# Will this change to a Trainium2 kernel pass its check?

The kernel runs 3 model parts in a row (f5, fnetb, gmlpl) on the 8 cores of one Trainium2 chip. It is written with Tile and Bass and kept as a source tree under src/, which a build step joins into one file. The check builds it, runs it in the instruction-level simulator with the race detector on, and compares the outputs with a reference. The source before the change passes.

## The change

~~~diff
--- a/src/common/env.py
+++ b/src/common/env.py
@@ -4,7 +4,7 @@
 class Env:
     def __init__(self, tc, ins, outs, arena):
         self.tc, self.nc, self.ins, self.outs, self.arena = tc, tc.nc, ins, outs, arena
-        self.pid = tc.nc.partition_id()
+        self.pid = tc.nc.sync.partition_id()
         self.consts = self.stream = None
         self.loads, self.w = [], {}
     def enter(self, stage):
--- a/src/common/stream.py
+++ b/src/common/stream.py
@@ -8,8 +8,10 @@
     "bdown": ("bias", 32, 2048, 1024), "bup0": ("bias", 0, 2048, 384), "bup1": ("bias", 0, 2432, 384),
     "bdown0": ("bias", 64, 0, 768), "bdown1": ("bias", 64, 768, 768),
     "bside": ("bias_gm", 0, 0, 384), "bgate": ("bias_gm", 0, 384, 384),
+    **{f"{kind}{sub}": ("norms", 32 * sub, 768 * i, 768) for sub in range(2) for i, kind in enumerate(("ga", "ba", "gb", "bb"))},
+    "g_in": ("norms", 64, 0, 1024), "b_in": ("norms", 64, 1024, 1024), "g_s": ("norms", 64, 2048, 384), "b_s": ("norms", 64, 2432, 384),
 }
-BIAS_BYTES = {"bias": 6144, "bias_gm": 1536}
+BIAS_BYTES = {"bias": 6144, "bias_gm": 1536, "norms": 6144}
 class Stream:
     def __init__(self, env):
         self.env = env
@@ -34,7 +36,8 @@
         tile_name, line, at, width = BIAS_ROWS[name]
         tile = self.env.bias[tile_name]
         view = tile[line:line + 1, at:at + width]
-        self.env.nc.sync.dma_start(view, src.rearrange("(a n) -> a n", a=1))
+        engine = self.env.nc.gpsimd if tile_name == "norms" else self.env.nc.sync
+        engine.dma_start(view, src.rearrange("(a n) -> a n", a=1))
         return Row(tile, view, self.env.consts.ones[line:line + 1, :])
 class Row:
     def __init__(self, tile, view, ones):
@@ -68,9 +71,11 @@
         return self
     def __call__(self, k, col, width):
         return self.tiles[k // self.step][:, k % self.step, col:col + width]
-def packed_row(env, name, key, groups, width):
-    t = env.sb(name, [128, width])
-    row = env.ins[key].rearrange("(g a n) -> g a n", g=groups, a=1).to_broadcast([groups, 128 // groups, width])
-    env.stream.load(t, [(t[:], row)], env.nc.gpsimd)
+def spread_row(env, name, row, groups, bank):
+    width = row.view.shape[1] // groups
+    t, ps, n = env.sb(name, [128, width]), env.ps(f"{name}_ps", bank), 128 // groups
+    for g in range(groups):
+        env.nc.tensor.matmul(ps[n * g:n * g + n, 0:width], row.ones(n), row(width * g, width), start=True, stop=True)
+    env.nc.scalar.copy(t[:], ps[:, 0:width])
     return t
 
--- a/src/f5/layer.py
+++ b/src/f5/layer.py
@@ -75,7 +75,8 @@
             spread(group, which, name, bank)
         warm(env, 1)
     spread(C.LATE, 2, "gate_a", 3)
-    warm(env, 6)
+    fnetb_tables.affine(env, 0, "a", (4, 5))
+    warm(env, 3)
     late = block.run(env, C.LATE, got["late"], w["own"]["late"], gates["late"], columns, w, (0, 1, 2, 3, 3, 7), 2, spread_rest)
     early = block.run(env, C.EARLY, got["early"], w["own"]["early"], gates["early"], columns, w, (4, 5, 6, 6, 6, 0), 0)
     next(late)
--- a/src/fnetb/config.py
+++ b/src/fnetb/config.py
@@ -22,7 +22,7 @@
 ]
 for _s, _m, _end in ((0, "fn0_mix", "f5_early"), (1, "fn1_mix", "gm_mix")):
     PLAN += [(f"uT{_s}", 1536, _m, _m), (f"fn_tmp{_s}", 1536, _m, _m), (f"m_rows{_s}", 1536, _m, _end), (f"m_out{_s}", 768, _m, _m)] + norms.plan(f"ln_a{_s}", G, _m, _m)
-    PLAN += [(f"{_k}_a{_s}", 768, "f5_front", _m) for _k in "gb"] + [(f"{_k}_b{_s}", 384, "f5_front", _end) for _k in "gb"]
+    PLAN += [(f"{_k}_a{_s}", 768, ("f5_att", "fn0_ffn")[_s], _m) for _k in "gb"] + [(f"{_k}_b{_s}", 384, ("fn0_ffn", "fn1_ffn")[_s], _end) for _k in "gb"]
     for _g in (1, 0):
         _a, _b = (("fn0_ffn", "f5_early"), ("fn1_ffn", "gm_mix" if _g == 0 else "fn1_ffn"))[_s]
         _first = "start" if _s == 0 else "fn1_mix"
--- a/src/fnetb/ffn.py
+++ b/src/fnetb/ffn.py
@@ -16,9 +16,9 @@
     norm = norms.Norm(env, f"ln_b{sub}{g}", 4, C.EPS, banks[1], keep_warm)
     norm.measure(ps[:, 0:W])
     norm.root()
-    affine, tmp, out = w[f"aff{sub}"], env.fp(f"{tag}_tmp", [128, W]), env.sb(f"{tag}_out", [128, W])
+    tmp, out = env.fp(f"{tag}_tmp", [128, W]), env.sb(f"{tag}_out", [128, W])
     rows = env.x_next[32 * g:32 * g + 32, :] if sub == 0 else None
-    norm.apply(out[:], ps[:, 0:W], affine["gb"][:], affine["bb"][:], tmp[:], rows)
+    norm.apply(out[:], ps[:, 0:W], w[f"gb{sub}"][:], w[f"bb{sub}"][:], tmp[:], rows)
     if sub == 0:
         yield ex.gather_rows(f"x1_all{g}", rows)
     else:
--- a/src/fnetb/layer.py
+++ b/src/fnetb/layer.py
@@ -1,7 +1,8 @@
 from src.common.order import run as run_to_end
 from src.fnetb import config as C, ffn, mixing, tables
 BIASES = {"bup0": "fnetb_b_m0up", "bdown0": "fnetb_b_m0down", "bup1": "fnetb_b_m1up", "bdown1": "fnetb_b_m1down"}
-EARLY_LOADS = [("f5_mod", "ct_rows", tables.load_token_rows), *(("f5_qkv", f"aff{s}", lambda env, s=s: tables.affine(env, s)) for s in range(2))]
+NORM_ROWS = {f"{kind}{norm}{sub}": f"fnetb_{kind}_{norm}{sub}" for sub in range(2) for norm in "ab" for kind in "gb"}
+EARLY_LOADS = [("f5_mod", "ct_rows", tables.load_token_rows)]
 LOADS = [
     *C.COS_D.entries("fnetb_cos_d"), *C.SIN_D.entries("fnetb_sin_d"),
     *C.WUP[0].entries("fnetb_w_m0up"), *C.WDOWN[0].entries("fnetb_w_m0down"),
--- a/src/fnetb/mixing.py
+++ b/src/fnetb/mixing.py
@@ -34,7 +34,7 @@
     for stage in stages:
         env.enter(stage)
     norm.root()
-    x1, out, aff = env.sb(f"m_rows{sub}", [64, C.D]), env.sb(f"m_out{sub}", [128, C.W]), w[f"aff{sub}"]
-    norm.apply(out[:], ps[:, 0:C.W], aff["ga"][:], aff["ba"][:], env.fp(f"fn_tmp{sub}", [128, C.W])[:], x1)
+    x1, out = env.sb(f"m_rows{sub}", [64, C.D]), env.sb(f"m_out{sub}", [128, C.W])
+    norm.apply(out[:], ps[:, 0:C.W], w[f"ga{sub}"][:], w[f"ba{sub}"][:], env.fp(f"fn_tmp{sub}", [128, C.W])[:], x1)
     return x1
 
--- a/src/fnetb/tables.py
+++ b/src/fnetb/tables.py
@@ -1,6 +1,6 @@
 from src.common.cores import own_rows
 from src.common.env import BF
-from src.common.stream import packed_row
+from src.common.stream import spread_row
 from src.fnetb import config as C
 def load_token_rows(env):
     out = []
@@ -20,10 +20,7 @@
     nc.scalar.copy(ct[:, :, 0, :], ps[:, :, 0, :])
     nc.scalar.mul(ct[:, :, 1, :], ps[:, :, 1, :], -1.0)
     return ct
-def affine(env, sub):
-    out = {}
-    for norm, groups in (("a", 2), ("b", 4)):
-        for kind in "gb":
-            out[kind + norm] = packed_row(env, f"{kind}_{norm}{sub}", f"fnetb_{kind}_{norm}{sub}", groups, C.D // groups)
-    return out
+def affine(env, sub, norm, banks):
+    for kind, bank in zip("gb", banks):
+        env.w[f"{kind}{norm}{sub}"] = spread_row(env, f"{kind}_{norm}{sub}", env.w[f"row_{kind}{norm}{sub}"], {"a": 2, "b": 4}[norm], bank)
 
--- a/src/gmlpl/config.py
+++ b/src/gmlpl/config.py
@@ -11,9 +11,9 @@
 WEIGHTS = [WSIDE, WGATE, WOUT]
 BUFFERS = {"h_all": ([128, 2, D], BF), "side_got": ([96, 128], F32), "gm_got": ([128, 2, D], BF), "y2_all": ([128, 2, D], BF)}
 PLAN = [
-    ("wpos", 1024, "f5_front", "gm_mix"), ("wposT", 1024, "fn1_mix", "gm_mix"), ("bpos", 512, "f5_front", "gm_mix"),
-    ("g_in", 512, "f5_front", "gm_in"), ("b_in", 512, "f5_front", "gm_in"), ("g_s", 768, "f5_front", "gm_mix"),
-    ("b_s", 768, "f5_front", "gm_mix"), ("in_tmp", 1024, "fn1_ffn", "gm_in"), ("h_out", 512, "fn1_ffn", "gm_in"), ("h_rows", 2048, "fn1_ffn", "gm_in"),
+    ("wpos", 1024, "f5_mod", "gm_mix"), ("wposT", 1024, "fn1_ffn", "gm_mix"), ("bpos", 512, "f5_mod", "gm_mix"),
+    ("g_in", 512, "fn1_ffn", "gm_in"), ("b_in", 512, "fn1_ffn", "gm_in"), ("g_s", 768, "fn1_ffn", "gm_mix"),
+    ("b_s", 768, "fn1_ffn", "gm_mix"), ("in_tmp", 1024, "fn1_ffn", "gm_in"), ("h_out", 512, "fn1_ffn", "gm_in"), ("h_rows", 2048, "fn1_ffn", "gm_in"),
     ("h_all", 4096, "fn1_mix", "gm_in"), ("gm_xT", 4096, "gm_in", "gm_in"), ("side", 1536, "gm_in", "gm_mix"),
     ("side_st", 64, "gm_in", "gm_mix"), ("side_row", 512, "gm_in", "gm_mix"), ("side_got", 512, "fn1_mix", "gm_mix"),
     ("side_ev", 384, "gm_in", "gm_mix"), ("side_mv", 32, "gm_in", "gm_mix"), ("side_rs", 32, "gm_in", "gm_mix"), ("side_tmp", 1536, "gm_mix", "gm_mix"),
--- a/src/gmlpl/layer.py
+++ b/src/gmlpl/layer.py
@@ -2,13 +2,13 @@
 from src.common.section import Section
 from src.gmlpl import enter, leave, spatial, tables
 BIASES = {"bout": "gmlpl_b_out0"}
-EARLY_LOADS = [("f5_qkv", "gm_norm", tables.norm_rows), ("f5_qkv", "gm_pos", tables.load_token_weights)]
+NORM_ROWS = {"g_in": "gmlpl_g_a0", "b_in": "gmlpl_b_a0", "g_s": "gmlpl_g_s0", "b_s": "gmlpl_b_s0"}
+EARLY_LOADS = [("f5_mod", "gm_pos", tables.load_token_weights)]
 LOADS = [("f5_out", "gm_in", tables.input_weights), ("f5_norm", "gm_out", tables.output_weights)]
 def run(env, ex, y1):
     w = env.w
     wside, bside, wgate, bgate = w["gm_in"]
-    g_in, b_in, g_s, b_s = w["gm_norm"]
-    every = enter.run(env, ex, y1, g_in, b_in)
+    every = enter.run(env, ex, y1, w["g_in"], w["b_in"])
     yield
     env.enter("gm_in")
     b = split.Split(env, "gm", 8, (0, 1, 2, 3))
@@ -21,7 +21,7 @@
         b.inner(s, gateT, wgate, 8, bgate, [])
     yield
     env.enter("gm_mix")
-    zT = spatial.run(env, side, got, gateT, *w["pos"], g_s, b_s)
+    zT = spatial.run(env, side, got, gateT, *w["pos"], w["g_s"], w["b_s"])
     got = leave.send(env, ex, zT, w["gm_out"][0])
     yield
     leave.finish(env, ex, got, w["gm_out"][1], y1)
--- a/src/gmlpl/spatial.py
+++ b/src/gmlpl/spatial.py
@@ -48,7 +48,7 @@
     zT = env.sb("zT", [128, 3, C.T])
     for c in range(3):
         ps = env.ps(f"mixed_ps{c}", 3 + c)
-        nc.tensor.matmul(ps[:, 0:C.T], k.ones[0:1, 0:128], bpos[:].rearrange("a q p -> a (q p)"), start=True, stop=False)
+        nc.tensor.matmul(ps[:, 0:C.T].rearrange("p (q t) -> p q t", q=2), k.ones[0:1, 0:128], bpos, start=True, stop=False)
         for q in range(2):
             nc.tensor.matmul(ps[:, 0:C.T], norm[:, q, 128 * c:128 * c + 128], wposT[:, q, :], start=False, stop=q == 1)
         nc.vector.tensor_tensor(zT[:, c, :], ps[:, 0:C.T], gateT[:, c, :], ALU.mult)
--- a/src/gmlpl/tables.py
+++ b/src/gmlpl/tables.py
@@ -1,6 +1,6 @@
 from concourse import bass
 from src.common.env import ALU, BF
-from src.common.stream import packed_row
+from src.common.stream import spread_row
 from src.gmlpl import config as C
 def input_weights(env):
     ins, out = env.ins, []
@@ -12,9 +12,9 @@
     return C.WOUT.load(env, env.ins["gmlpl_w_out0"]), env.w["bout"]
 def load_token_weights(env):
     w = env.sb("wpos", [128, 2, C.T])
-    env.stream.load(w, [(w[:], env.ins["gmlpl_w_pos0"].rearrange("(p q) s -> p q s", q=2))], env.nc.gpsimd)
-    b = env.sb("bpos", [1, 2, 128])
-    env.stream.load(b, [(b[:], env.ins["gmlpl_b_pos0"].rearrange("(p q) a -> a q p", q=2))], env.nc.gpsimd)
+    env.stream.load(w, [(w[:], env.ins["gmlpl_w_pos0"].rearrange("(p q) s -> p q s", q=2))])
+    b = env.sb("bpos", [1, C.T])
+    env.stream.load(b, [(b[:], env.ins["gmlpl_b_pos0"].rearrange("s a -> a s"))])
     return w, b
 def token_weights(env, w, b):
     nc = env.nc
@@ -26,9 +26,8 @@
             nc.tensor.transpose(ps[:, src, q, :], w[:, q, src:C.T:2], env.consts.ident[:])
     wT = env.sb("wposT", [128, 2, C.T])
     nc.scalar.copy(wT[:], ps[:].rearrange("p s q t -> p s (q t)"))
-    return wT, b
-def norm_rows(env):
-    g_in = packed_row(env, "g_in", "gmlpl_g_a0", 4, 256)
-    b_in = packed_row(env, "b_in", "gmlpl_b_a0", 4, 256)
-    return g_in, b_in, packed_row(env, "g_s", "gmlpl_g_s0", 1, C.MINE), packed_row(env, "b_s", "gmlpl_b_s0", 1, C.MINE)
+    return wT, b[:].rearrange("a (p q) -> a q p", q=2)
+def norms(env, banks):
+    for name, groups, bank in (("g_in", 4, banks[0]), ("b_in", 4, banks[1]), ("g_s", 1, banks[0]), ("b_s", 1, banks[1])):
+        env.w[name] = spread_row(env, name, env.w[f"row_{name}"], groups, bank)
 
--- a/src/schedule.py
+++ b/src/schedule.py
@@ -6,7 +6,7 @@
 from src.common.stream import Stream
 from src.common.warm import warm
 from src.f5 import config as f5_config, layer as f5
-from src.fnetb import config as fnetb_config, layer as fnetb, mixing
+from src.fnetb import config as fnetb_config, layer as fnetb, mixing, tables as fnetb_tables
 from src.gmlpl import config as gmlpl_config, layer as gmlpl, tables as gmlpl_tables
 STAGES = ["start", "x0", "x1", "f5_mod", "f5_front", "f5_qkv", "f5_att", "f5_out", "f5_norm", "f5_ffn",
           "fn0_mix", "fn0_ffn", "f5_early", "fn1_mix", "fn1_ffn", "fn1_early", "gm_in", "gm_mix", "gm_out", "end"]
@@ -16,8 +16,9 @@
     with tc.sbuf_pool(name="sbuf", bufs=1) as sbuf, tc.psum_pool(name="psum", bufs=1) as psum:
         env = Env(tc, ins, outs, Arena(sbuf, psum, plan, STAGES, LIMIT))
         env.stream = Stream(env)
-        biases = {**f5.BIASES, **fnetb.BIASES, **gmlpl.BIASES}
+        biases, norms = {**f5.BIASES, **fnetb.BIASES, **gmlpl.BIASES}, {**fnetb.NORM_ROWS, **gmlpl.NORM_ROWS}
         rows = [("f5_mod", name, lambda env, n=name: env.stream.row(n, env.ins[biases[n]])) for name in biases]
+        rows += [("f5_qkv", f"row_{name}", lambda env, n=name: env.stream.row(n, env.ins[norms[n]])) for name in norms]
         late = [("f5_front", "late consts", lambda env: env.consts.late(env))]
         env.loads = f5.HEAD + rows + late + fnetb.EARLY_LOADS + gmlpl.EARLY_LOADS + f5.LOADS + fnetb.LOADS + gmlpl.LOADS
         with tc.manual_schedule():
@@ -25,7 +26,8 @@
                 env.consts = consts.Consts(env, lambda: env.enter("start"))
                 env.enter("x0")
                 every, late, early = f5.run(env, ex)
-                fillers = (lambda: (f5.store_late(env, every), warm(env, 8)), lambda: env.enter("f5_early"))
+                fillers = (lambda: (f5.store_late(env, every), fnetb_tables.affine(env, 0, "b", (3, 4)),
+                                    fnetb_tables.affine(env, 1, "a", (5, 6)), warm(env, 8)), lambda: env.enter("f5_early"))
                 x = fnetb.first(env, ex, lambda s: every[:, s, :], [every], late, fillers)
                 early = run_to_end(early)
             with round_of(env, {**f5_config.REST_BUFFERS, **fnetb_config.LAST_BUFFERS, **gmlpl_config.BUFFERS}) as ex:
@@ -36,7 +38,9 @@
     next(hot)
     next(cold)
     env.w["pos"] = gmlpl_tables.token_weights(env, *env.w["gm_pos"])
-    warm(env, 12)
+    fnetb_tables.affine(env, 1, "b", (3, 4))
+    gmlpl_tables.norms(env, (5, 6))
+    warm(env, 8)
     next(hot)
     next(cold)
     y1 = next(hot)
~~~

## Review

The diff moves norm rows from packed_row loads to a new "norms" bias tile with matmul spreading. In src/common/stream.py, the file of the second hunk, how does row fetch its tile, what does Row.ones return, and which wait does a direct dma_start there carry?

~~~text
$ cat -n src/common/stream.py | sed -n '1,78p'
1	from concourse import mybir
2	RING = 24
3	RUN = 1024
4	SHORT = 256
5	BIAS_ROWS = {
6	    "bout": ("bias", 0, 0, 1024),
7	    "bo": ("bias", 0, 1024, 1024), "bup": ("bias", 32, 0, 2048),
8	    "bdown": ("bias", 32, 2048, 1024), "bup0": ("bias", 0, 2048, 384), "bup1": ("bias", 0, 2432, 384),
9	    "bdown0": ("bias", 64, 0, 768), "bdown1": ("bias", 64, 768, 768),
10	    "bside": ("bias_gm", 0, 0, 384), "bgate": ("bias_gm", 0, 384, 384),
11	}
12	BIAS_BYTES = {"bias": 6144, "bias_gm": 1536}
13	class Stream:
14	    def __init__(self, env):
15	        self.env = env
16	        self.sems = [env.tc.alloc_semaphore(f"stream{i}") for i in range(RING)]
17	        self.n, self.gate = 0, None
18	    def load(self, tile, pieces, engine=None, run=None):
19	        if engine is self.env.nc.gpsimd:
20	            for dst, src in pieces:
21	                engine.dma_start(dst, src)
22	            return
23	        sem, gate, self.gate = self.sems[self.n % RING], self.gate, None
24	        self.n += 1
25	        with self.env.tc.tile_critical(name=f"load{self.n}", done={(sem, 16 * len(pieces)): [tile[:]]}) as section:
26	            if gate is not None:
27	                info = mybir.DependencyInfo(mybir.DependencyClass.Sync, mybir.DependencyReason.DATA)
28	                self.env.tc.add_manual_dep(section, gate.ins.name, info, reason="the exchange has the DMA engines first")
29	            for dst, src in pieces:
30	                (engine or self.env.nc.sync).dma_start(dst, src, max_dma_last_dim=run).then_inc(sem, 16)
31	    def hold(self, ins):
32	        self.gate = ins
33	    def row(self, name, src):
34	        tile_name, line, at, width = BIAS_ROWS[name]
35	        tile = self.env.bias[tile_name]
36	        view = tile[line:line + 1, at:at + width]
37	        self.env.nc.sync.dma_start(view, src.rearrange("(a n) -> a n", a=1))
38	        return Row(tile, view, self.env.consts.ones[line:line + 1, :])
39	class Row:
40	    def __init__(self, tile, view, ones):
41	        self.tile, self.view, self._ones = tile, view, ones
42	    def __call__(self, col, width):
43	        return self.view[:, col:col + width]
44	    def ones(self, n):
45	        return self._ones[:, 0:n]
46	class Blocks:
47	    def __init__(self, name, n_k, width, step, first, last):
48	        self.name, self.n_k, self.width, self.step, self.last = name, n_k, width, step, last
49	        n = n_k // step
50	        self.first = [first] * n if isinstance(first, str) else first
51	        self.tiles = [None] * n
52	    def plan(self):
53	        return [(f"{self.name}.{i}", 2 * self.step * self.width, first, self.last) for i, first in enumerate(self.first)]
54	    def entries(self, key, engine=None):
55	        stages = list(dict.fromkeys(self.first))
56	        return [(stage, self.name, lambda env, stage=stage: self.load(env, env.ins[key], stage, engine)) for stage in stages]
57	    def load(self, env, src, stage=None, engine=None):
58	        for i, first in enumerate(self.first):
59	            if stage in (None, first):
60	                lo, tile = 128 * self.step * i, env.sb(f"{self.name}.{i}", [128, self.step, self.width])
61	                rows = src[lo:lo + 128 * self.step, :].rearrange("(k p) n -> p k n", p=128)
62	                run = None
63	                if self.step == 1 and self.width > RUN:
64	                    tile_view, rows = tile[:, 0, :], rows[:, 0, :]
65	                    run = max(r for r in (512, 768, 1024) if self.width % r == 0)
66	                env.stream.load(tile, [(tile[:] if run is None else tile_view, rows)], engine and getattr(env.nc, engine), run)
67	                self.tiles[i] = tile
68	        return self
69	    def __call__(self, k, col, width):
70	        return self.tiles[k // self.step][:, k % self.step, col:col + width]
71	def packed_row(env, name, key, groups, width):
72	    t = env.sb(name, [128, width])
73	    row = env.ins[key].rearrange("(g a n) -> g a n", g=groups, a=1).to_broadcast([groups, 128 // groups, width])
74	    env.stream.load(t, [(t[:], row)], env.nc.gpsimd)
75	    return t
~~~

Stream.row fetches env.bias by tile name and returns a Row, whose ones(n) gives the first n elements of that line of consts.ones; its DMA carries no explicit wait or increment and takes no RING semaphore. In Stream.load, GPSIMD loads bypass RING and the others take it. The diff adds calls to src/schedule.py: which stages, pools and enter calls surround the new affine and norms calls, and where are the loads started?

~~~text
$ cat -n src/schedule.py | sed -n '1,60p'
1	from src.common import consts
2	from src.common.arena import Arena
3	from src.common.env import Env
4	from src.common.exchange import round_of
5	from src.common.order import run as run_to_end
6	from src.common.stream import Stream
7	from src.common.warm import warm
8	from src.f5 import config as f5_config, layer as f5
9	from src.fnetb import config as fnetb_config, layer as fnetb, mixing
10	from src.gmlpl import config as gmlpl_config, layer as gmlpl, tables as gmlpl_tables
11	STAGES = ["start", "x0", "x1", "f5_mod", "f5_front", "f5_qkv", "f5_att", "f5_out", "f5_norm", "f5_ffn",
12	          "fn0_mix", "fn0_ffn", "f5_early", "fn1_mix", "fn1_ffn", "fn1_early", "gm_in", "gm_mix", "gm_out", "end"]
13	LIMIT = 212800
14	def run(tc, ins, outs):
15	    plan = consts.PLAN + f5_config.PLAN + fnetb_config.PLAN + gmlpl_config.PLAN
16	    with tc.sbuf_pool(name="sbuf", bufs=1) as sbuf, tc.psum_pool(name="psum", bufs=1) as psum:
17	        env = Env(tc, ins, outs, Arena(sbuf, psum, plan, STAGES, LIMIT))
18	        env.stream = Stream(env)
19	        biases = {**f5.BIASES, **fnetb.BIASES, **gmlpl.BIASES}
20	        rows = [("f5_mod", name, lambda env, n=name: env.stream.row(n, env.ins[biases[n]])) for name in biases]
21	        late = [("f5_front", "late consts", lambda env: env.consts.late(env))]
22	        env.loads = f5.HEAD + rows + late + fnetb.EARLY_LOADS + gmlpl.EARLY_LOADS + f5.LOADS + fnetb.LOADS + gmlpl.LOADS
23	        with tc.manual_schedule():
24	            with round_of(env, {**f5_config.BUFFERS, **fnetb_config.FIRST_BUFFERS}) as ex:
25	                env.consts = consts.Consts(env, lambda: env.enter("start"))
26	                env.enter("x0")
27	                every, late, early = f5.run(env, ex)
28	                fillers = (lambda: (f5.store_late(env, every), warm(env, 8)), lambda: env.enter("f5_early"))
29	                x = fnetb.first(env, ex, lambda s: every[:, s, :], [every], late, fillers)
30	                early = run_to_end(early)
31	            with round_of(env, {**f5_config.REST_BUFFERS, **fnetb_config.LAST_BUFFERS, **gmlpl_config.BUFFERS}) as ex:
32	                tail(env, ex, mixing.run(env, 1, *x, ("fn1_mix",)), late, early)
33	def tail(env, ex, x1, late, early):
34	    env.enter("fn1_ffn")
35	    hot, cold = fnetb.last(env, ex, 1, x1, (0, 1, 2, 3, 4)), fnetb.last(env, ex, 0, x1, (5, 6, 0, 1, 5))
36	    next(hot)
37	    next(cold)
38	    env.w["pos"] = gmlpl_tables.token_weights(env, *env.w["gm_pos"])
39	    warm(env, 12)
40	    next(hot)
41	    next(cold)
42	    y1 = next(hot)
43	    gm = gmlpl.run(env, ex, y1)
44	    next(gm)
45	    next(cold)
46	    f5.send_rest(ex, late, early)
47	    next(gm)
48	    next(hot, None)
49	    next(gm)
50	    f5.store_rest(env, ex)
51	    next(gm)
52	    next(cold)
53	    next(cold, None)
54	    for g in (1, 0):
55	        fnetb.store_set(env, ex, g)
56	    next(gm, None)
~~~

The calls sit in fillers[0] handed to fnetb.first, and in tail between two rounds of hot and cold; lines 14-56 do not show where loads start. The diff's env.py hunk holds Env and enter: when does a load entry run, how are sb and ps placed, and what depends on the changed partition_id engine?

~~~text
$ cat -n src/common/env.py | sed -n '1,60p'
1	from concourse import mybir
2	BF, F32 = mybir.dt.bfloat16, mybir.dt.float32
3	ACT, ALU = mybir.ActivationFunctionType, mybir.AluOpType
4	class Env:
5	    def __init__(self, tc, ins, outs, arena):
6	        self.tc, self.nc, self.ins, self.outs, self.arena = tc, tc.nc, ins, outs, arena
7	        self.pid = tc.nc.partition_id()
8	        self.consts = self.stream = None
9	        self.loads, self.w = [], {}
10	    def enter(self, stage):
11	        for first, name, load in self.loads:
12	            if first == stage:
13	                self.w[name] = load(self)
14	    def sb(self, name, shape, dtype=BF):
15	        return self.arena.tile(name, shape, dtype)
16	    def fp(self, name, shape):
17	        return self.arena.tile(name, shape, F32)
18	    def ps(self, name, bank, shape=(128, 512), dtype=F32):
19	        return self.arena.bank(name, bank, shape, dtype)
~~~

Line 17 of src/schedule.py builds Arena from sbuf, psum, plan, STAGES and LIMIT, imported from src/common/arena.py. In that file, how does a tile get its offset, and what happens when its stage has not begun or has ended?

~~~text
$ cat -n src/common/arena.py | sed -n '1,70p'
1	import random
2	from concourse import mybir
3	ALIGN = 32
4	BANK = 2048
5	SEEDS = 60
6	def haste(placed, at, size, a, b):
7	    cost = 0
8	    for lo, hi, x, y in placed:
9	        if lo < at + size and at < hi:
10	            gap = a - y if y < a else x - b
11	            cost += {1: 8, 2: 3, 3: 1}.get(gap, 0)
12	    return cost
13	def fit(plan, stages, order, limit):
14	    placed, out, total = [], {}, 0
15	    for i in order:
16	        name, size, first, last = plan[i]
17	        a, b = stages.index(first), stages.index(last)
18	        size, at = -(-size // ALIGN) * ALIGN, 0
19	        for lo, hi, x, y in sorted(placed):
20	            if x <= b and a <= y and lo < at + size and at < hi:
21	                at = hi
22	        if at + size > limit:
23	            return None
24	        total += haste(placed, at, size, a, b)
25	        placed.append((at, at + size, a, b))
26	        out[name] = at
27	    return total, out
28	def solve(plan, stages, limit):
29	    assert len({e[0] for e in plan}) == len(plan), "two entries share a name"
30	    assert all(stages.index(a) <= stages.index(b) for _, _, a, b in plan), "an entry ends before it starts"
31	    fits = []
32	    for seed in range(SEEDS):
33	        rnd = random.Random(seed)
34	        weight = [e[1] * (1 + (0.5 * rnd.random() if seed else 0)) for e in plan]
35	        fits.append(fit(plan, stages, sorted(range(len(plan)), key=lambda i: -weight[i]), limit))
36	    fits = [f for f in fits if f]
37	    assert fits, f"no fit within {limit}; bytes per stage: {peaks(plan, stages)}"
38	    return min(fits, key=lambda f: f[0])[1]
39	def peaks(plan, stages):
40	    return {s: sum(size for _, size, a, b in plan if stages.index(a) <= i <= stages.index(b)) for i, s in enumerate(stages)}
41	class Arena:
42	    def __init__(self, sbuf, psum, plan, stages, limit):
43	        self.sbuf, self.psum = sbuf, psum
44	        self.offsets = solve(plan, stages, limit)
45	        self.sizes = {name: size for name, size, _, _ in plan}
46	    def tile(self, name, shape, dtype):
47	        words = 1
48	        for n in shape[1:]:
49	            words *= n
50	        size = words * mybir.dt.size(dtype)
51	        assert size <= self.sizes[name], f"{name}: {size} bytes, {self.sizes[name]} planned"
52	        return self.sbuf.tile(shape, dtype, name=name, offset=self.offsets[name])
53	    def bank(self, name, first, shape=(128, 512), dtype=mybir.dt.float32):
54	        return self.psum.tile(list(shape), dtype, name=name, offset=first * BANK)
~~~

Arena stages decide only offsets, and enter only runs loads of that stage; env.pid came from nc.partition_id. Three questions from the diff: which uses of pid exist and on which engine, where are env.bias and BIAS_BYTES set, and where is each stage entered relative to fillers?

~~~text
$ grep -rnE 'pid\b|partition_id|BIAS_BYTES|env\.bias|\.enter\(|fillers|own_rows|stream\.hold|gpsimd\b' src
src/gmlpl/layer.py:13:    env.enter("gm_in")
src/gmlpl/layer.py:23:    env.enter("gm_mix")
src/gmlpl/tables.py:8:        cols = bass.ds(env.pid * C.MINE + first, C.MINE)
src/gmlpl/tables.py:15:    env.stream.load(w, [(w[:], env.ins["gmlpl_w_pos0"].rearrange("(p q) s -> p q s", q=2))], env.nc.gpsimd)
src/gmlpl/tables.py:17:    env.stream.load(b, [(b[:], env.ins["gmlpl_b_pos0"].rearrange("(p q) a -> a q p", q=2))], env.nc.gpsimd)
src/gmlpl/tables.py:22:        nc.gpsimd.affine_select(w[:, q, :], w[:, q, :], [[-1, C.T]], ALU.is_ge, 0.0, base=q, channel_multiplier=2)
src/schedule.py:25:                env.consts = consts.Consts(env, lambda: env.enter("start"))
src/schedule.py:26:                env.enter("x0")
src/schedule.py:28:                fillers = (lambda: (f5.store_late(env, every), warm(env, 8)), lambda: env.enter("f5_early"))
src/schedule.py:29:                x = fnetb.first(env, ex, lambda s: every[:, s, :], [every], late, fillers)
src/schedule.py:34:    env.enter("fn1_ffn")
src/common/cores.py:6:def own_rows(tile, dram, first, n_sets, pid, pieces=1):
src/common/cores.py:7:    view = dram.rearrange("(g s) (h c) -> h g s c", s=256, h=pieces)[:, first:first + n_sets, bass.ds(pid * SET, SET), :]
src/common/stream.py:12:BIAS_BYTES = {"bias": 6144, "bias_gm": 1536}
src/common/stream.py:19:        if engine is self.env.nc.gpsimd:
src/common/stream.py:35:        tile = self.env.bias[tile_name]
src/common/stream.py:74:    env.stream.load(t, [(t[:], row)], env.nc.gpsimd)
src/common/consts.py:3:from src.common.stream import BIAS_BYTES
src/common/consts.py:9:    ("fold_f", 256, "f5_front", "f5_ffn"), ("fold", 128, "f5_front", "end"), *((name, size, "start", "end") for name, size in BIAS_BYTES.items()),
src/common/consts.py:28:        nc.gpsimd.memset(self.zeros[:], 0.0)
src/common/consts.py:29:        env.bias = {name: env.sb(name, [65, size // 2]) for name, size in BIAS_BYTES.items()}
src/common/consts.py:59:        env.nc.gpsimd.tensor_copy(self.fold[:].rearrange("p q m -> p (q m)"), full[:])
src/common/env.py:7:        self.pid = tc.nc.partition_id()
src/common/norms.py:29:    env.nc.gpsimd.tensor_tensor(out, out, env.consts.minus_half[0:out.shape[0], 0:out.shape[1]], ALU.pow)
src/fnetb/mixing.py:33:    env.stream.hold(norm.landed)
src/fnetb/mixing.py:35:        env.enter(stage)
src/fnetb/layer.py:12:    env.enter("fn0_ffn")
src/fnetb/tables.py:1:from src.common.cores import own_rows
src/fnetb/tables.py:9:        env.stream.load(rows, own_rows(rows, env.ins[key], 0, 2, env.pid))
src/f5/layer.py:34:        env.enter(name)
src/f5/layer.py:47:        env.enter(name)
src/f5/layer.py:65:    env.enter("f5_att")
src/f5/layer.py:82:    env.enter("f5_out")
src/f5/layer.py:86:    env.enter("f5_norm")
src/f5/layer.py:89:    env.enter("f5_ffn")
src/f5/block.py:2:from src.common.cores import own_rows
src/f5/block.py:8:    env.stream.load(x, own_rows(x, env.ins["f5_x"], group.first, group.n_sets, env.pid, group.G))
src/f5/block.py:35:        env.stream.hold(landed)
src/f5/qkv.py:40:        env.nc.gpsimd.memset(tile[64:128, :], 0.0)
~~~

The list shows pid at gmlpl/tables.py:8, fnetb/tables.py:9 and f5/block.py:8, and bias tiles allocated at consts.py:29. Fillers is not entered there but in fnetb.first. The layer.py hunk of f5 puts affine on banks 4 and 5 after spread: which bank users precede it, is f5_qkv entered before, and what does GPSIMD do then?

~~~text
$ cat -n src/f5/layer.py | sed -n '22,101p'
22	    stage = front.run(env, xT)
23	    next(stage)
24	    sc = modulation.silu_column(env, w["cond"])
25	    product = modulation.Product(env, "mod_ps", 1, modulation.FIRST, turned=True)
26	    product.bias(w["bmod"])
27	    qkv.rows_of_ones(env, k)
28	    tables = rope.tables(env, *w["rope"])
29	    next(stage)
30	    mine = modulation.first(env, product, sc, w["wmod"])
31	    next(stage)
32	    rows = modulation.send(ex, mine)
33	    for name in ("x1", "f5_mod"):
34	        env.enter(name)
35	    for _ in range(3):
36	        warm(env, 2, 0)
37	        next(stage)
38	    warm(env, 2, 0)
39	    g1, m0 = modulation.gain_and_shift(env, rows)
40	    wk = qkv.scale(env, "k", g1, 5)
41	    warm(env, 3, 7)
42	    ck = qkv.column(env, "k", w["bqkv"], m0, 0)
43	    projection = qkv.Projection(env, xT, *tables)
44	    begun = projection.begin(wk, 0, 384)
45	    next(stage)
46	    for name in ("f5_front", "f5_qkv"):
47	        env.enter(name)
48	    projection.end(begun, ck, k)
49	    wq = qkv.scale(env, "q", g1, 5)
50	    begun = projection.begin(wk, 384, 768)
51	    cq = qkv.column(env, "q", w["bqkv"], m0, 0)
52	    projection.end(begun, ck, k)
53	    begun = projection.begin(wq, 256, 512)
54	    wv = qkv.scale(env, "v", g1, 8)
55	    projection.end(begun, cq, q)
56	    row_v = qkv.value_row(env, w["bqkv"], m0, 0)
57	    for lo in (512, 0):
58	        projection.end(projection.begin(wq, lo, lo + 256), cq, q)
59	    rest = modulation.rest(env, ex, sc, w["wmod"], w["bmod"])
60	    return Attention(env, *heads, xT, wv, row_v), rest
61	def run(env, ex):
62	    w = env.w
63	    heads = qkv.open_heads(env)
64	    attention, rest = head(env, ex, heads)
65	    env.enter("f5_att")
66	    mixed = attention.run()
67	    scale, shift = modulation.scale_and_shift(env, rest)
68	    columns = (scale, shift, scale, shift)
69	    got = {name: ex.scatter(f"got_{name}", mixed[name][:]) for name in ("late", "early")}
70	    gates = {g.name: [] for g in (C.LATE, C.EARLY)}
71	    def spread(group, which, name, bank):
72	        gates[group.name].append(modulation.spread(env, rest, group, which, name, bank))
73	    def spread_rest():
74	        for group, which, name, bank in ((C.LATE, 5, "gate_f", 5), (C.EARLY, 2, "gate_a", 3), (C.EARLY, 5, "gate_f", 4)):
75	            spread(group, which, name, bank)
76	        warm(env, 1)
77	    spread(C.LATE, 2, "gate_a", 3)
78	    warm(env, 6)
79	    late = block.run(env, C.LATE, got["late"], w["own"]["late"], gates["late"], columns, w, (0, 1, 2, 3, 3, 7), 2, spread_rest)
80	    early = block.run(env, C.EARLY, got["early"], w["own"]["early"], gates["early"], columns, w, (4, 5, 6, 6, 6, 0), 0)
81	    next(late)
82	    env.enter("f5_out")
83	    next(early)
84	    next(late)
85	    next(late)
86	    env.enter("f5_norm")
87	    next(late)
88	    env.consts.finish(env, w["late consts"])
89	    env.enter("f5_ffn")
90	    y_late = next(late)
91	    every = ex.gather_rows("y_late_all", y_late[:, 0:768], (0, 1))
92	    run_to_end(late)
93	    for _ in range(3):
94	        next(early)
95	    w["ct"] = fnetb_tables.token_tables(env, w["ct_rows"])
96	    return every, y_late, early
97	def send_rest(ex, y_late, y_early):
98	    ex.gather_rows("y_early_all", y_early[:], (0,))
99	    ex.gather_rows("y_late_end", y_late[:, 768:1024], (0, 1))
100	def store_late(env, every):
101	    block.store(env, C.LATE, every, 0, 768)
~~~

Rows load on GPSIMD at line 47, before spread; early has had four nexts (lines 83, 93-94) before fnetb.first. Hazards named: bank sharing at banks 4-5, 3-6 in the filler and 3-6 in tail; pid on SP; SBUF starts. The NORM_ROWS hunk leads to fnetb/layer.py: when do fillers run and where do hot and cold pause?

~~~text
$ cat -n src/fnetb/layer.py | sed -n '1,60p'
1	from src.common.order import run as run_to_end
2	from src.fnetb import config as C, ffn, mixing, tables
3	BIASES = {"bup0": "fnetb_b_m0up", "bdown0": "fnetb_b_m0down", "bup1": "fnetb_b_m1up", "bdown1": "fnetb_b_m1down"}
4	EARLY_LOADS = [("f5_mod", "ct_rows", tables.load_token_rows), *(("f5_qkv", f"aff{s}", lambda env, s=s: tables.affine(env, s)) for s in range(2))]
5	LOADS = [
6	    *C.COS_D.entries("fnetb_cos_d"), *C.SIN_D.entries("fnetb_sin_d"),
7	    *C.WUP[0].entries("fnetb_w_m0up"), *C.WDOWN[0].entries("fnetb_w_m0down"),
8	    *C.WUP[1].entries("fnetb_w_m1up"), *C.WDOWN[1].entries("fnetb_w_m1down"),
9	]
10	def first(env, ex, every, tiles, own, meanwhile):
11	    x1 = mixing.run(env, 0, every, tiles, own, ("fn0_mix",))
12	    env.enter("fn0_ffn")
13	    env.x_next = env.sb("x_next", [64, C.D])
14	    one, two = ffn.run(env, ex, 0, 1, x1, (0, 1, 2, 3, 4)), ffn.run(env, ex, 0, 0, x1, (5, 6, 0, 1, 5))
15	    next(one)
16	    next(two)
17	    meanwhile[0]()
18	    for stage in (one, two):
19	        next(stage)
20	    got = {1: next(one), 0: next(two)}
21	    meanwhile[1]()
22	    return lambda s: got[s // 2][:, s % 2, :], list(got.values()), env.x_next
23	def last(env, ex, g, x1, banks):
24	    return ffn.run(env, ex, 1, g, x1, banks, in_steps=g == 0, keep_warm=3 * g)
25	def end(stage):
26	    run_to_end(stage)
27	def store_set(env, ex, g):
28	    ffn.store(env, ex, g)
~~~

Filler and tail both run between the first and second next of ffn.run generators, with banks (0,1,2,3,4) for one and (5,6,0,1,5) for two, while the spreads take 3-6. The ffn.py hunk leads there: which of these banks hold sums still open at the first yield, and how far has each generator gone?

~~~text
$ cat -n src/fnetb/ffn.py | sed -n '1,50p'
1	from src.common import norms, packed, split
2	from src.fnetb import config as C
3	W = C.D // 4
4	def run(env, ex, sub, g, x1, banks, in_steps=False, keep_warm=0):
5	    nc, w = env.nc, env.w
6	    tag = f"fn{sub}{g}"
7	    every = ex.gather_rows(f"m{sub}_all{g}", x1[32 * g:32 * g + 32, :])
8	    yield
9	    block = split.block_in_steps if in_steps else split.block
10	    part = yield from block(env, tag, every, w[f"wup{sub}"], w[f"bup{sub}"], w[f"wdown{sub}"], C.D, banks[0:4])
11	    got = ex.scatter(f"m{sub}_got{g}", part[:])
12	    yield
13	    ps = env.ps(f"{tag}_down", banks[4])
14	    own = lambda c: packed.row_picks(env.consts.ident, x1, range(32 * g, 32 * g + 32), W * c, W)
15	    split.fold(env, ps, got, C.D, w[f"bdown{sub}"], own)
16	    norm = norms.Norm(env, f"ln_b{sub}{g}", 4, C.EPS, banks[1], keep_warm)
17	    norm.measure(ps[:, 0:W])
18	    norm.root()
19	    affine, tmp, out = w[f"aff{sub}"], env.fp(f"{tag}_tmp", [128, W]), env.sb(f"{tag}_out", [128, W])
20	    rows = env.x_next[32 * g:32 * g + 32, :] if sub == 0 else None
21	    norm.apply(out[:], ps[:, 0:W], affine["gb"][:], affine["bb"][:], tmp[:], rows)
22	    if sub == 0:
23	        yield ex.gather_rows(f"x1_all{g}", rows)
24	    else:
25	        yield out
26	        result = env.sb(f"y1_rows{g}", [32, C.D])
27	        for c in range(4):
28	            nc.scalar.copy(result[:, W * c:W * c + W], out[32 * c:32 * c + 32, :])
29	        ex.gather_rows(f"y1_all{g}", result[:])
30	def store(env, ex, g):
31	    env.nc.sync.dma_start(env.outs[1][256 * g:256 * g + 256, :].rearrange("(p q) c -> p q c", q=2), ex[f"y1_all{g}"][:])
~~~

gmlpl/layer.py's hunk uses split.Split(env, "gm", 8, (0, 1, 2, 3)), so the module is src/common/split.py, which ffn.run likely also uses for its five banks. Which bank index does each step of a Split allocate, and which tile stays open across a yield?

~~~text
$ cat -n src/common/split.py | sed -n '1,80p'
1	from src.common import packed
2	from src.common.env import ACT, BF
3	from src.common.section import Section
4	T = 256
5	class Split:
6	    def __init__(self, env, tag, n_blocks, banks):
7	        self.env, self.nc, self.tag, self.n_blocks, self.banks = env, env.nc, tag, n_blocks, banks
8	        self.xT = env.sb(f"{tag}_xT", [128, n_blocks, 2, 128]) if n_blocks else None
9	    def open_banks(self, n=4):
10	        self.ps = [self.env.ps(f"{self.tag}_ps{i}", bank) for i, bank in enumerate(self.banks[:n])]
11	        self.free, self.used = [None] * n, 0
12	    def bank(self, s):
13	        i = self.used % len(self.ps)
14	        self.used += 1
15	        s.touch(self.ps[i])
16	        s.need("pe", self.free[i])
17	        return self.ps[i], i
18	    def turn(self, s, every):
19	        tokens, half = [], self.n_blocks // 2
20	        for part, engine in enumerate(("act", "dve")):
21	            ps, i = self.bank(s)
22	            view = ps[:].bitcast(BF)[:, 0:half * 256].rearrange("p (k q t) -> p k q t", k=half, q=2)
23	            for k in range(half):
24	                for q in range(2):
25	                    lo = 128 * (half * part + k)
26	                    mm = self.nc.tensor.transpose(view[:, k, q, :], every[:, q, lo:lo + 128], self.env.consts.ident[:])
27	            s.need(engine, s.mark("pe", mm))
28	            copy = self.nc.scalar.copy if engine == "act" else self.nc.vector.tensor_copy
29	            self.free[i] = s.mark(engine, copy(self.xT[:, half * part:half * part + half], view))
30	            tokens.append(self.free[i])
31	        return tokens
32	    def inner(self, s, out, w, n_k, bias, tokens, which=range(3)):
33	        last = []
34	        for c in which:
35	            ps, i = self.bank(s)
36	            self.nc.tensor.matmul(ps[:, 0:T], bias(128 * c, 128), bias.ones(T), start=True, stop=False)
37	            s.need("pe", *tokens)
38	            for k in range(n_k):
39	                mm = self.nc.tensor.matmul(ps[:, 0:T], w(k, 128 * c, 128), self.xT[:, k].rearrange("p q t -> p (q t)"), start=False, stop=k == n_k - 1)
40	            s.need("act", s.mark("pe", mm))
41	            self.free[i] = s.mark("act", self.nc.scalar.activation(out[:, c, :], ps[:, 0:T], ACT.Gelu_apprx_tanh))
42	            last.append(self.free[i])
43	        return last
44	    def partial(self, s, part, zT, w, width, tokens):
45	        half = width // 2
46	        s.need("pe", *tokens)
47	        for q in range(2):
48	            for n in range(2):
49	                ps, i = self.bank(s)
50	                for c in range(3):
51	                    mm = packed.full(self.nc, ps[:, 0:half], zT[:, c, 128 * q:128 * q + 128], w(c, half * n, half), c == 0, c == 2)
52	                engine = ("dve", "act")[n]
53	                s.need(engine, s.mark("pe", mm))
54	                copy = self.nc.scalar.copy if n else self.nc.vector.tensor_copy
55	                self.free[i] = s.mark(engine, copy(part[:, q, half * n:half * n + half], ps[:, 0:half]))
56	def block_in_steps(env, tag, every, wup, bup, wdown, width, banks):
57	    b = Split(env, tag, 6, banks)
58	    hidT, part = env.sb(f"{tag}_hidT", [128, 3, T]), env.sb(f"{tag}_part", [128, 2, width])
59	    b.open_banks()
60	    with Section(env, f"{tag}_0", [b.xT, hidT, every, wup, bup, "ident"]) as s:
61	        b.inner(s, hidT, wup, 6, bup, b.turn(s, every), range(2))
62	    yield
63	    b.open_banks()
64	    with Section(env, f"{tag}_1", [b.xT, hidT, wup, bup, part, wdown]) as s:
65	        b.partial(s, part, hidT, wdown, width, b.inner(s, hidT, wup, 6, bup, [], range(2, 3)))
66	    return part
67	def block(env, tag, every, wup, bup, wdown, width, banks):
68	    b = Split(env, tag, 6, banks)
69	    hidT, part = env.sb(f"{tag}_hidT", [128, 3, T]), env.sb(f"{tag}_part", [128, 2, width])
70	    b.open_banks()
71	    with Section(env, tag, [b.xT, hidT, part, every, wup, bup, wdown, "ident"]) as s:
72	        tokens = b.turn(s, every)
73	        b.partial(s, part, hidT, wdown, width, b.inner(s, hidT, wup, 6, bup, tokens))
74	    return part
75	    yield
76	def fold(env, ps, got, width, bias, extra):
77	    w = width // 4
78	    packed.rows_by_weight(env.nc, ps, 4, w, w, lambda q: env.consts.fold[:, q, :], lambda q, col, size: got[:, q, col:col + size], 2, bias, extra)
~~~

ffn.py:7-8 only sends a gather before its first yield, and split.py opens banks later, so neither filler nor tail meets an open Split sum. Modulation and block tiles at banks 3-6 remain, as does the engine at gmlpl/tables.py:8. Which tile takes which bank over src/, and on which engine do the pid loads run?

~~~text
$ grep -rnE 'env\.ps\(|\.load\(env|stream\.row\(|bass\.ds|input_weights\(|def (scale_and_shift|spread|warm)|cols\b' src
src/gmlpl/tables.py:5:def input_weights(env):
src/gmlpl/tables.py:8:        cols = bass.ds(env.pid * C.MINE + first, C.MINE)
src/gmlpl/tables.py:9:        out += [w.load(env, ins["gmlpl_w_in0"][:, cols]), env.stream.row(row, ins["gmlpl_b_in0"][cols])]
src/gmlpl/tables.py:12:    return C.WOUT.load(env, env.ins["gmlpl_w_out0"]), env.w["bout"]
src/gmlpl/tables.py:23:    ps = env.ps("wpos_ps", 7, (128, 2, 2, 128), BF)
src/gmlpl/leave.py:12:    halves = [env.ps(f"y2_ps{i}", 3 + i) for i in range(2)]
src/gmlpl/enter.py:9:    ps = env.ps("in_ps", 0)
src/gmlpl/spatial.py:32:    ps = env.ps("side_back", 6, (128, 8, 2, 6))
src/gmlpl/spatial.py:50:        ps = env.ps(f"mixed_ps{c}", 3 + c)
src/schedule.py:20:        rows = [("f5_mod", name, lambda env, n=name: env.stream.row(n, env.ins[biases[n]])) for name in biases]
src/common/warm.py:2:def warm(env, n, bank=BANK, size=512):
src/common/warm.py:4:        ps, zeros = env.ps("warm", bank), env.consts.zeros
src/common/cores.py:7:    view = dram.rearrange("(g s) (h c) -> h g s c", s=256, h=pieces)[:, first:first + n_sets, bass.ds(pid * SET, SET), :]
src/common/split.py:10:        self.ps = [self.env.ps(f"{self.tag}_ps{i}", bank) for i, bank in enumerate(self.banks[:n])]
src/common/stream.py:56:        return [(stage, self.name, lambda env, stage=stage: self.load(env, env.ins[key], stage, engine)) for stage in stages]
src/common/ffn.py:17:        self.t_ps = [env.ps(f"{tag}_t{i}", banks[i], (128, 4, 128), BF) for i in range(2)]
src/common/ffn.py:18:        self.up_ps = [env.ps(f"{tag}_u{i}", banks[2 + i]) for i in range(len(self.chunks))] if up else []
src/common/ffn.py:19:        self.down_ps = env.ps(f"{tag}_d", banks[5]) if down else None
src/common/norms.py:12:        self.ps = self.env.ps(f"{self.tag}_ps", self.bank, (128, 6 * self.G))
src/fnetb/mixing.py:8:    uT, ps = env.sb(f"uT{sub}", [128, 6, 128]), [env.ps(f"u_ps{sub}{i}", i, (128, 3, 128)) for i in range(2)]
src/fnetb/mixing.py:9:    out, ready = env.ps(f"y_ps{sub}", 2), []
src/fnetb/tables.py:15:    ps = env.ps("ct_ps", 7, (128, 4, 2, 64), BF)
src/fnetb/ffn.py:13:    ps = env.ps(f"{tag}_down", banks[4])
src/f5/layer.py:8:    ("start", "cond", modulation.load), ("start", "x", lambda env: front.load(env, 0)), ("x0", "bmod", modulation.load_bias),
src/f5/layer.py:9:    ("x0", "rope", rope.load), ("x0", "x", lambda env: front.load(env, 1)), ("x0", "m", lambda env: modulation.load_weights(env, 0)),
src/f5/layer.py:10:    ("x0", "x", lambda env: front.load(env, 2)), ("x0", "m", lambda env: modulation.load_weights(env, 1)),
src/f5/layer.py:11:    ("x0", "x", lambda env: front.load(env, 3, 4)), ("x0", "k", lambda env: qkv.load(env, "k")), ("x0", "x", lambda env: front.load(env, 5)),
src/f5/layer.py:12:    ("x1", "bqkv", qkv.load_bias), ("x1", "q", lambda env: qkv.load(env, "q")), ("x1", "v", lambda env: qkv.load(env, "v")),
src/f5/layer.py:71:    def spread(group, which, name, bank):
src/f5/layer.py:73:    def spread_rest():
src/f5/front.py:22:    ps = env.ps("x_t", 2 + i % 2, (128, 8, 128), BF)
src/f5/rope.py:22:    ps = env.ps("cs_t", 5, (64, 6, 128), BF)
src/f5/rope.py:31:            ps = env.ps(f"cs_{i}{u}", 4 + 2 * i + u)
src/f5/block.py:14:        ps = env.ps(f"got_ps{g}_{group.name}", banks[g], (128, 2, 128), BF)
src/f5/block.py:36:    ps = env.ps(f"o_ps_{name}", banks[2])
src/f5/attention.py:6:def cols(g, q):
src/f5/attention.py:14:        self.s_ps = [env.ps(f"s_ps{i}", 2 * i, (128, 2, 512)) for i in range(2)]
src/f5/attention.py:15:        self.e_ps = [env.ps(f"e_ps{i}", 4 + i, (128, 2, 256)) for i in range(2)]
src/f5/attention.py:16:        self.m_ps, self.o_ps = env.ps("m_ps", 6, (1, 2, 128)), env.ps("o_ps", 7)
src/f5/attention.py:24:            mm = self.nc.tensor.matmul(ps[:, u, 0:384], self.q[h][:, cols(g, j)], self.k[h][:, 384 * u:384 * u + 384], start=True, stop=True)
(51 lines in all)
~~~

gmlpl/tables.py:9 loads with no engine, so sync, like block.py:8 and fnetb/tables.py:9; attention owns banks 0-7 earlier. The 51 matches were cut, so those of modulation's banks that f5/layer.py does not name stay unseen. wpos and bpos now join RING at stream.py:23-25: what does tile_critical's done promise when a semaphore returns 24 loads later?

~~~text
$ grep -rnE 'def tile_critical|done: |done is|done_|[^_a-z]done\b.*(sem|wait|tile)|def partition_id|sem.*(reuse|monoton|cumul|baseline)' lib/concourse
(library or docs, not printed)
~~~

The hits put tile_critical at lib/concourse/tile_rust.pyi line 849 with its done argument at line 854, but no line gave the promise. Reading there, because wpos and bpos stay unread until tail while RING comes round: when a later critical takes the same semaphore, does Tile wait, rebase the count, or refuse?

~~~text
$ cat -n lib/concourse/tile_rust.pyi | sed -n '849,925p'
(library or docs, not printed)
~~~

Lines 849-855 of tile_rust.pyi gave only a signature, so they did not show how a returning ring semaphore is treated; that hazard stays open, as do SBUF fit and the remaining banks of modulation. The Split sums read in filler and tail came out clean. Does the changed kernel pass the check?

## Verdict

1. The change replaces GPSIMD broadcast loads by rows in a 6144-byte norms tile, spread with matmuls and scalar copies. wpos and bpos join sync's RING, and the partition id is read on SP.
2. Row extents: four times 768 is 3072 elements and 1024+1024+384+384 is 2816, within 6144/2 = 3072; consts.py:29 gives 65 lines, so line 64 exists.
3. pid: block.py:8, fnetb/tables.py:9 and gmlpl/tables.py:9 name no engine, so stream.py:30 and 37 use sync.
4. Banks 3-6 in filler and tail: ffn.py:7-8 only sends a gather before the first yield; split.py:59 and 70 open banks afterwards. Between the yields of the paused early generator, ffn already took banks 0-6 before the change, so early likely keeps no sum there. Banks 4-5, taken right after f5/layer.py:77, follow attention.run, before block.run's bodies start. Modulation's banks were seen only where f5/layer.py names them, so this part is open.
5. SBUF order: fn0_ffn is entered at fnetb/layer.py:12 and fn1_ffn at schedule.py:34, each ahead of the spreads into tiles planned from it; g_a0 and b_a0, planned from f5_att, are spread after its entry at f5/layer.py:65. Rows load at f5_qkv, entered at f5/layer.py:46-47, before all spreads.
6. Open: Arena's fit within 212800 with the 6144 bytes of the norms tile throughout, and RING reuse while wpos and bpos wait until tail. The ring weighs most; Tile likely orders returning semaphores, so the kernel likely passes.

Forecast: passes.

## The check

~~~text
tile_stack_f5_fnetb_gmlpl.py: 34 modules, 1553 lines
Relative error of output 0 in the simulator: 2.430e-03
Relative error of output 1 in the simulator: 4.557e-03
Relative error of output 2 in the simulator: 6.009e-03
1 passed
~~~

## What the pass rests on

The changed kernel passed, so the open bank, fit and ring questions did not fire in this run. The earlier grep put e_ps on banks 4 and 5 at src/f5/attention.py:15, the banks of the new f5 spread. Is e_ps opened in the constructor, before attention.run, and where are its last reads?

~~~text
$ cat -n src/f5/attention.py | sed -n '1,75p'
1	from concourse import mybir
2	from src.common.env import ACT, ALU, F32
3	from src.common.section import Section
4	from src.f5 import config as C
5	UNITS = [(h, g) for g in (1, 2, 0) for h in range(2)]
6	def cols(g, q):
7	    return slice(256 * g + q, 256 * g + 256, 2)
8	class Attention:
9	    def __init__(self, env, q, k, v, xT, wm, row_v):
10	        self.env, self.nc, self.q, self.k, self.v, self.xT, self.wm, self.row_v = env, env.nc, q, k, v, xT, wm, row_v
11	        self.neg, self.rec = env.sb("neg_m", [128, 12]), env.sb("rec", [128, 2, 2, 1], F32)
12	        self.p = [env.sb(f"p{h}", [128, 6, C.T]) for h in range(2)]
13	        self.out = {g.name: env.sb(f"mix_{g.name}", [128, g.slots, 128]) for g in (C.LATE, C.EARLY)}
14	        self.s_ps = [env.ps(f"s_ps{i}", 2 * i, (128, 2, 512)) for i in range(2)]
15	        self.e_ps = [env.ps(f"e_ps{i}", 4 + i, (128, 2, 256)) for i in range(2)]
16	        self.m_ps, self.o_ps = env.ps("m_ps", 6, (1, 2, 128)), env.ps("o_ps", 7)
17	        self.free = {}
18	        self.maxed, self.rowed, self.weighed, self.multiplied, self.valued = {}, {}, {}, {}, None
19	        self.exps = 0
20	    def maximum(self, s, unit, j):
21	        (h, g), ps = UNITS[unit], self.s_ps[j]
22	        s.need("pe", self.free.get(f"s{j}"))
23	        for u in range(2):
24	            mm = self.nc.tensor.matmul(ps[:, u, 0:384], self.q[h][:, cols(g, j)], self.k[h][:, 384 * u:384 * u + 384], start=True, stop=True)
25	        s.need("dve", s.mark("pe", mm))
26	        at = 2 * unit + j
27	        red = self.nc.vector.tensor_reduce(self.neg[:, at:at + 1], ps[:, :, 0:384], mybir.AxisListType.XY, ALU.max, negate=True)
28	        self.free[f"s{j}"] = self.maxed[unit, j] = s.mark("dve", red)
29	    def append(self, s, unit):
30	        h, g = UNITS[unit]
31	        s.need("pe", self.maxed[unit, 0], self.maxed[unit, 1], self.free.get("m"))
32	        for j in range(2):
33	            mm = self.nc.tensor.matmul(self.m_ps[:, j, :], self.neg[:, 2 * unit + j:2 * unit + j + 1], self.env.consts.ident[:], start=True, stop=True)
34	        s.need("act", s.mark("pe", mm))
35	        row = self.q[h][64:65, 256 * g:256 * g + 256].rearrange("a (p q) -> a q p", q=2)
36	        self.free["m"] = self.rowed[unit] = s.mark("act", self.nc.scalar.copy(row, self.m_ps[:]))
37	    def weights(self, s, unit, tiles):
38	        h, g = UNITS[unit]
39	        tokens = slice(256 * g, 256 * g + 256)
40	        for i in tiles:
41	            b = self.exps % 2
42	            self.exps += 1
43	            s.need("pe", self.rowed[unit], self.free.get(f"e{b}"))
44	            for j in range(2):
45	                r = slice(128 * (i + j), 128 * (i + j) + 128)
46	                mm = self.nc.tensor.matmul(self.e_ps[b][:, j, :], self.k[h][:, r], self.q[h][:, tokens], start=True, stop=True)
47	            s.need("act", s.mark("pe", mm))
48	            exp = self.nc.scalar.activation(self.p[h][:, i:i + 2, tokens], self.e_ps[b][:], ACT.Exp, scale=0.125)
49	            self.free[f"e{b}"] = self.weighed[unit] = s.mark("act", exp)
50	    def product(self, s, unit):
51	        (h, g), ps = UNITS[unit], self.o_ps[:, 0:260].rearrange("p (q h e) -> p q h e", q=2, h=2)
52	        s.need("pe", self.weighed[unit], self.valued, self.free.get("o"))
53	        for j in range(2):
54	            for i in range(6):
55	                mm = self.nc.tensor.matmul(ps[:, j, h, :], self.p[h][:, i, cols(g, j)], self.v[:, i, h, :], start=i == 0, stop=i == 5)
56	        self.multiplied[unit] = s.mark("pe", mm)
57	    def finish(self, s, unit, out):
58	        ps = self.o_ps[:, 0:260].rearrange("p (q h e) -> p q h e", q=2, h=2)
59	        s.need("dve", self.multiplied[unit])
60	        s.need("dve", s.mark("dve", self.nc.vector.reciprocal(self.rec[:], ps[:, :, :, 64:65])))
61	        rec = self.rec[:].to_broadcast([128, 2, 2, 64])
62	        div = self.nc.vector.tensor_tensor(out.rearrange("p q (h e) -> p q h e", h=2), ps[:, :, :, 0:64], rec, ALU.mult)
63	        self.free["o"] = s.mark("dve", div)
64	        return self.free["o"]
65	    def values(self, s, lo):
66	        ps = self.o_ps[:, 0:256].rearrange("p (i e) -> p i e", i=2)
67	        s.need("pe", self.free.get("o"))
68	        for i in range(2):
69	            u, at = divmod(lo + i, 3)
70	            r = slice(128 * at, 128 * at + 128)
71	            self.nc.tensor.matmul(ps[:, i, :], self.env.consts.ones[0:1, 0:128], self.row_v[:], start=True, stop=False)
72	            for k in range(8):
73	                mm = self.nc.tensor.matmul(ps[:, i, :], self.xT[u][:, k, r], self.wm[:, k, :], start=False, stop=k == 7)
74	        s.need("act", s.mark("pe", mm))
75	        copy = self.nc.scalar.copy(self.v[:, lo:lo + 2, :, 0:64], ps.rearrange("p i (h e) -> p i h e", h=2))
~~~

Line 15 opens e_ps in the constructor, which f5/layer.py:60 calls, and weights at lines 46-48 uses it; lines 1-75 do not show the Section body of run. What does the check report when the first spread takes banks 4 and 5 before attention.run rather than after it?

In f5.run, fnetb_tables.affine(env, 0, "a", (4, 5)) comes after attention.run, so the new tiles on banks 4 and 5 follow the last uses of e_ps, opened at src/f5/attention.py:15. Placed before attention.run, the spread opens its tiles while e_ps is still to be written by the matmuls at line 46 and read by the exponentials at line 48. The new slots then need a release of e_ps whose uses lie later in program order, so Tile's scheduler should find a deadlock at the build.

~~~diff
--- a/src/f5/layer.py
+++ b/src/f5/layer.py
@@ -63,6 +63,7 @@
     heads = qkv.open_heads(env)
     attention, rest = head(env, ex, heads)
     env.enter("f5_att")
+    fnetb_tables.affine(env, 0, "a", (4, 5))
     mixed = attention.run()
     scale, shift = modulation.scale_and_shift(env, rest)
     columns = (scale, shift, scale, shift)
@@ -75,7 +76,6 @@
             spread(group, which, name, bank)
         warm(env, 1)
     spread(C.LATE, 2, "gate_a", 3)
-    fnetb_tables.affine(env, 0, "a", (4, 5))
     warm(env, 3)
     late = block.run(env, C.LATE, got["late"], w["own"]["late"], gates["late"], columns, w, (0, 1, 2, 3, 3, 7), 2, spread_rest)
     early = block.run(env, C.EARLY, got["early"], w["own"]["early"], gates["early"], columns, w, (4, 5, 6, 6, 6, 0), 0)
~~~

The check should fail at the build with a deadlock over a tile slot: the spread's PSUM tile on bank 4 would wait for e_ps to be released, while attention's later uses of e_ps come after it.

~~~text
tile_stack_f5_fnetb_gmlpl.py: 34 modules, 1553 lines
Relative error of output 0 in the simulator: 2.430e-03
Relative error of output 1 in the simulator: 4.557e-03
Relative error of output 2 in the simulator: 6.009e-03
1 passed
~~~

The earlier place passed with the same errors, so the position after attention.run is not what the pass rests on; likely Tile orders overlapping bank uses itself. What it likely cannot repair is a row overwritten before its spread. What does the check report when gain and shift rows share elements of the norms tile?

In src/common/stream.py the offset 768 * i gives ga, ba, gb and bb separate elements on lines 0 and 32 of norms. All norm rows load at f5_qkv, before any spread, so each must survive until its spread. With 768 * (i // 2), ba lands on ga and bb on gb; NORM_ROWS loads each gain before its shift, so spread_row copies the shift as the gain. Writer and reader stay ordered and use one tensor, so the comparison with the reference should fail on wrong values.

~~~diff
--- a/src/common/stream.py
+++ b/src/common/stream.py
@@ -8,7 +8,7 @@
     "bdown": ("bias", 32, 2048, 1024), "bup0": ("bias", 0, 2048, 384), "bup1": ("bias", 0, 2432, 384),
     "bdown0": ("bias", 64, 0, 768), "bdown1": ("bias", 64, 768, 768),
     "bside": ("bias_gm", 0, 0, 384), "bgate": ("bias_gm", 0, 384, 384),
-    **{f"{kind}{sub}": ("norms", 32 * sub, 768 * i, 768) for sub in range(2) for i, kind in enumerate(("ga", "ba", "gb", "bb"))},
+    **{f"{kind}{sub}": ("norms", 32 * sub, 768 * (i // 2), 768) for sub in range(2) for i, kind in enumerate(("ga", "ba", "gb", "bb"))},
     "g_in": ("norms", 64, 0, 1024), "b_in": ("norms", 64, 1024, 1024), "g_s": ("norms", 64, 2048, 384), "b_s": ("norms", 64, 2432, 384),
 }
 BIAS_BYTES = {"bias": 6144, "bias_gm": 1536, "norms": 6144}
~~~

The kernel should build and run without a race or deadlock report, and the comparison with the reference should fail with wrong values, since the fnetb gains are replaced by their shifts.

~~~text
tile_stack_f5_fnetb_gmlpl.py: 34 modules, 1553 lines
Relative error of output 0 in the simulator: 2.430e-03
Relative error of output 1 in the simulator: 1.000e+00
Relative error of output 2 in the simulator: 1.097e+00
E   AssertionError: relative error 1.000172e+00 > 2e-2 in output 1
E   assert 1.0001721715746772 < 0.02
1 failed
~~~

## Why

In src/common/stream.py, BIAS_ROWS gives every row of the norms tile elements of its own, so a gain loaded at f5_qkv is not overwritten by a shift before spread_row copies it. With 768 * (i // 2), which laid the fnetb shifts over the gains, output 1 went to an error of 1.000 and output 2 to 1.097, while output 0 stayed at 2.430e-03. The runs do not isolate the gmlpl rows, the other PSUM orders, the fit within LIMIT or the reuse of RING semaphores.

The first try slipped in taking e_ps, merely opened at src/f5/attention.py:15, to make an earlier spread on banks 4 and 5 wait for its later uses; that kernel built and passed with unchanged errors.

In these runs, rows loaded ahead of their use held while each kept its own elements, and the comparison failed when fnetb gains and shifts shared them.

Read before the verdict: src/common/stream.py:1-78, src/schedule.py:1-60, src/common/env.py:1-60, src/common/arena.py:1-70, src/f5/layer.py:22-101, src/fnetb/layer.py:1-60, src/fnetb/ffn.py:1-50, src/common/split.py:1-80, lib/concourse/tile_rust.pyi:849-925.
